# Will this change to a Trainium2 kernel pass its check?

The kernel runs 3 model parts in a row (ditl, mixerb, mamba370) on the 8 cores of one Trainium2 chip. It is written with Tile and Bass and kept as a source tree under src/, which a build step joins into one file. The check builds it, runs it in the instruction-level simulator with the race detector on, and compares the outputs with a reference. The source before the change passes.

## The change

~~~diff
--- a/src/common/consts.py
+++ b/src/common/consts.py
@@ -1,7 +1,7 @@
 import numpy as np
 from concourse import mybir
 ALU = mybir.AluOpType
-NEVER = -1e30
+NEVER = -(2.0**100)
 EPSILONS = (1e-6, 1e-5)
 def dram(nc):
     return nc.inline_tensor(np.eye(256, dtype=np.float32), name="const_eye")
--- a/src/common/memory_map.py
+++ b/src/common/memory_map.py
@@ -98,6 +98,7 @@
 _put("y0_rows_a", [128, 2, 1024], BF16, "fin", "end")
 _put("ht", [128, 2, 768], BF16, "tok0", "tok1", at=BUFFERS["w_mod_a"][0])
 _put("u", [128, 3, 768], BF16, "tok0", "tok1")
+_put("tu_root", [128, 2, 384], BF16, "tok0", "tok1")
 _put("x1m", [128, 2, 768], BF16, "tok0", "sum1")
 _put("xc", [128, 2, 768], BF16, "chan0", "chan1")
 _put("hidm", [128, 3, 256], BF16, "chan0", "chan1")
--- a/src/common/mlp.py
+++ b/src/common/mlp.py
@@ -1,23 +1,23 @@
 from concourse import mybir
 ACTF = mybir.ActivationFunctionType
 N = 256
-def up_gelu(prog, sec, w, tiles, hid, bias, banks, ready=None, free=()):
+def up_gelu(prog, sec, w, tiles, hid, bias, banks, ready=None):
     nc, pe, act = prog.nc, prog.pe, prog.act
     outs = [prog.banks.f32(banks[m])[:, 0:N] for m in range(hid.shape[1])]
-    last, done = len(tiles) - 1, {}
+    order = [k for k, _ in ready] if ready else list(range(len(tiles)))
+    done = {}
     def step(m, k):
-        inst = nc.tensor.matmul(outs[m], w[:, k, m * 128 : (m + 1) * 128], tiles[k], start=k == 0, stop=k == last)
-        if k == last:
+        inst = nc.tensor.matmul(outs[m], w[:, k, m * 128 : (m + 1) * 128], tiles[k], start=k == order[0], stop=k == order[-1])
+        if k == order[-1]:
             done[m] = pe.up(inst)
     if ready:
-        for k in range(last + 1):
-            pe.after(ready[k])
+        for k, mark in ready:
+            pe.after(mark)
             for m in range(len(outs)):
-                pe.after(free[m] if k == 0 and m < len(free) else None)
                 step(m, k)
     else:
         for m in range(len(outs)):
-            for k in range(last + 1):
+            for k in range(len(tiles)):
                 step(m, k)
     made = []
     for m, out in enumerate(outs):
--- a/src/mixerb/channel_mix.py
+++ b/src/mixerb/channel_mix.py
@@ -5,7 +5,7 @@
     sb = prog.sb
     hc, hid = sb("hc"), sb("hidm")
     bias = sb("col_b")[:, B_UP[block] : B_UP[block] + 3]
-    made = up_gelu(prog, sec, sb(f"cu{block}"), [hc[:, ft, :] for ft in range(FT)], hid, bias, UP_BANKS, ready, (None, None, copied[0]))
+    made = up_gelu(prog, sec, sb(f"cu{block}"), [hc[:, ft, :] for ft in range(FT)], hid, bias, UP_BANKS, ready)
     down_parts(prog, sec, sb(f"cd{block}"), hid, sb(f"partm{block}"), made, DOWN, free=(copied[0], copied[1], None, made[0]))
     idle.table(prog, "exp")
     sec.hold(prog.pe, hc)
--- a/src/mixerb/channel_norm.py
+++ b/src/mixerb/channel_norm.py
@@ -1,49 +1,50 @@
 from concourse import mybir
 from src.common import idle
-from src.common.norms import inverse_root, root_and_shift, stats_from
-from src.mixerb.config import B_C, B_TD, EPS, FT, G_C, HALF, MEAN, RSTD, SHIFT, TURN_BANKS, VAR, WARM_BANK, X1_PAIRS
+from src.common.norms import inverse_root, stats_from
+from src.mixerb.config import B_C, B_TD, EPS, G_C, HALF, MEAN, RSTD, TURN_BANKS, VAR, WARM_BANK, X1_PAIRS
 ALU, ACTF = mybir.AluOpType, mybir.ActivationFunctionType
+ORDER = (4, 5, 0, 1, 2, 3)
 def normalize(prog, sec, block, mixed):
     nc, sb, banks = prog.nc, prog.sb, prog.banks
     pe, act, dve = prog.pe, prog.act, prog.dve
     x1, xc, hc, st, col = sb("x1m"), sb("xc"), sb("hc"), sb("stat3"), sb("col_b")
     wide = [banks.wide(p, HALF) for p in X1_PAIRS]
     halves = lambda t, j: t[:, j, :].rearrange("p (n f) -> p n f", n=2)
-    stats = []
+    rooted = []
     for j in range(2):
+        s = st[:, j, :]
         dve.after(mixed[j])
-        stats.append(stats_from(prog, [wide[j][:, 0, :], wide[j][:, 1, :]], st[:, j, :]))
-        if j == 0:
-            s = st[:, 0, :]
-            root = inverse_root(prog, s[:, RSTD : RSTD + 1], s[:, VAR : VAR + 1], EPS, stats[0])
-    shift = root_and_shift(prog, st[:, 1, :], EPS)
-    dve.after(root)
-    normed = [dve.up(nc.vector.tensor_scalar(halves(xc, 0), wide[0], s[:, MEAN : MEAN + 1], s[:, RSTD : RSTD + 1], ALU.subtract, ALU.mult))]
-    td_bias = [col[:, B_TD[block] + j : B_TD[block] + j + 1] for j in range(2)]
-    copied = [dve.up(nc.vector.tensor_scalar(halves(x1, 0), wide[0], td_bias[0], None, ALU.add))]
-    s = st[:, 1, :]
-    act.after(shift)
-    normed.append(act.up(nc.scalar.activation(halves(xc, 1), wide[1], ACTF.Identity, bias=s[:, SHIFT : SHIFT + 1], scale=s[:, RSTD : RSTD + 1])))
+        m = stats_from(prog, [wide[j][:, 0, :], wide[j][:, 1, :]], s)
+        rooted.append(inverse_root(prog, s[:, RSTD : RSTD + 1], s[:, VAR : VAR + 1], EPS, m))
     idle.table(prog, "gelu")
     idle.keep_warm(prog, sec, WARM_BANK, 14)
+    place = lambda ft: (TURN_BANKS[ft // 4], ft % 4 * 256)
     for j in range(2):
-        pe.after(normed[j])
-        for ft in range(FT):
-            c = ft % 3 * 256 + j * 128
-            inst = nc.tensor.transpose(banks.b16(TURN_BANKS[ft // 3])[:, c : c + 128], xc[:, j, ft * 128 : (ft + 1) * 128], sb("ident")[:])
-            if ft == 2:
-                half = pe.up(inst)
-        whole = pe.up(inst)
-    made = []
-    for ft in range(FT):
-        src = banks.b16(TURN_BANKS[ft // 3])[:, ft % 3 * 256 : (ft % 3 + 1) * 256]
-        gain, bias = col[:, G_C[block] + ft : G_C[block] + ft + 1], col[:, B_C[block] + ft : B_C[block] + ft + 1]
-        dve.after(half if ft == 0 else whole if ft == 3 else None)
-        made.append(dve.up(nc.vector.tensor_scalar(hc[:, ft, :], src, gain, bias, ALU.mult, ALU.add)))
-    dve.after(normed[1])
-    copied.append(dve.up(nc.vector.tensor_scalar(halves(x1, 1), wide[1], td_bias[1], None, ALU.add)))
+        s = st[:, j, :]
+        dve.after(rooted[j])
+        pe.after(dve.up(nc.vector.tensor_scalar(halves(xc, j), wide[j], s[:, MEAN : MEAN + 1], s[:, RSTD : RSTD + 1], ALU.subtract, ALU.mult)))
+        for ft in ORDER:
+            bank, c = place(ft)
+            inst = nc.tensor.transpose(banks.b16(bank)[:, c + j * 128 : c + (j + 1) * 128], xc[:, j, ft * 128 : (ft + 1) * 128], sb("ident")[:])
+            if ft == ORDER[1]:
+                on_act = pe.up(inst)
+        turned = pe.up(inst)
+    act.after(on_act)
+    dve.after(turned)
+    made = {}
+    for ft in ORDER:
+        bank, c = place(ft)
+        src, scale, shift = banks.b16(bank)[:, c : c + 256], col[:, G_C[block] + ft : G_C[block] + ft + 1], col[:, B_C[block] + ft : B_C[block] + ft + 1]
+        if ft >= 4:
+            made[ft] = act.up(nc.scalar.activation(hc[:, ft, :], src, ACTF.Identity, bias=shift, scale=scale))
+        else:
+            made[ft] = dve.up(nc.vector.tensor_scalar(hc[:, ft, :], src, scale, shift, ALU.mult, ALU.add))
+    copied = []
+    for j in range(2):
+        bias = col[:, B_TD[block] + j : B_TD[block] + j + 1]
+        copied.append(dve.up(nc.vector.tensor_scalar(halves(x1, j), wide[j], bias, None, ALU.add)))
     sec.hold(pe, xc, sb("ident"))
     sec.hold(dve, xc, hc, col, x1, st, *banks.pairs)
-    sec.hold(act, xc, st, sb("eps"), *banks.pairs)
-    return made, copied
+    sec.hold(act, hc, col, st, sb("eps"), banks.pair(TURN_BANKS[0] // 2))
+    return [(ft, made[ft]) for ft in (0, 4, 1, 2, 5, 3)], copied
 
--- a/src/mixerb/config.py
+++ b/src/mixerb/config.py
@@ -9,6 +9,6 @@
 ROW_BANKS, X1_PAIRS, TURN_BANKS = (6, 7), (3, 0), (2, 3)
 WARM_ROWS = 0
 WARM_BANK = 4
-UP_BANKS, SUM_BANK = (4, 5, 6), 2
+UP_BANKS, SUM_BANK = (4, 5, 3), 2
 DOWN = ((7, (0, 1)), (0, (2, 3)), (1, (4,)), (4, (5,)))
 
--- a/src/mixerb/plan.py
+++ b/src/mixerb/plan.py
@@ -1,9 +1,9 @@
 from src.mixerb import channel_mix, channel_norm, sums, token_mix, token_norm
 def mix(prog, block, every):
     with prog.section(f"block{block}") as sec:
-        ready, read = token_norm.normalize(prog, sec, block, every)
+        ready, scaled = token_norm.normalize(prog, sec, block, every)
         token_mix.mix_bias(prog, sec, block)
-        mixed = token_mix.mix(prog, sec, block, every, ready, read)
+        mixed = token_mix.mix(prog, sec, block, every, ready, scaled)
         normed, copied = channel_norm.normalize(prog, sec, block, mixed)
         channel_mix.run(prog, sec, block, normed, copied)
     prog.exchange.scatter(f"partm{block}", prog.sb(f"partm{block}"))
--- a/src/mixerb/token_mix.py
+++ b/src/mixerb/token_mix.py
@@ -11,21 +11,20 @@
             for n in range(2):
                 nc.tensor.matmul(prog.banks.wide(m, HALF)[:, n, :], tu[:, j, m * 128 : (m + 1) * 128], bias[:, n * HALF : (n + 1) * HALF],
                                  start=j == 0, stop=False)
-def mix(prog, sec, block, every, ready, read):
+def mix(prog, sec, block, every, ready, scaled):
     nc, sb, banks = prog.nc, prog.sb, prog.banks
     pe, act = prog.pe, prog.act
-    h, u, tu, td = sb("ht"), sb("u"), sb(f"tu{block}"), sb(f"td{block}")
+    h, u, tu, td = sb("ht"), sb("u"), sb("tu_root"), sb(f"td{block}")
     sec.hold(pe, h, tu, td, u, every, sb("ident"))
     made = []
     up = lambda j, m, n: nc.tensor.matmul(banks.wide(m, HALF)[:, n, :], tu[:, j, m * 128 : (m + 1) * 128], h[:, j, n * HALF : (n + 1) * HALF],
                                           start=False, stop=j == 1)
-    pe.after(ready[0])
+    pe.after(ready[0], scaled)
     for m in range(3):
         for n in range(2):
             up(0, m, n)
-    pe.after(*read)
+    pe.after(ready[1])
     residual(prog, every, 0)
-    pe.after(ready[1])
     for m in range(3):
         up(1, m, 0)
         act.after(pe.up(up(1, m, 1)))
--- a/src/mixerb/token_norm.py
+++ b/src/mixerb/token_norm.py
@@ -3,30 +3,27 @@
 from src.common.norms import inverse_root, stats_from
 from src.common.store import turn_tile
 from src.mixerb.config import EPS, FT, HALF, MEAN, ROW_BANKS, RSTD, VAR, WARM_ROWS
-ALU = mybir.AluOpType
+ALU, ACTF = mybir.AluOpType, mybir.ActivationFunctionType
 D = FT * 128
 def normalize(prog, sec, block, every):
-    nc, sb, pe, dve = prog.nc, prog.sb, prog.pe, prog.dve
+    nc, sb, pe, act, dve = prog.nc, prog.sb, prog.pe, prog.act, prog.dve
     st, h, gain = sb("stat3"), sb("ht"), sb(f"g_t{block}")
     x = [prog.banks.b16(b)[:, 0:D] for b in ROW_BANKS]
     idle.keep_warm(prog, sec, WARM_ROWS, 10)
     turned = [pe.up(turn_tile(prog, prog.banks.b16(ROW_BANKS[j]), [every], j)) for j in range(2)]
-    rooted = []
+    ready = []
     for j in range(2):
         s = st[:, j, :]
         dve.after(turned[j])
         m = stats_from(prog, [x[j][:, 0:HALF], x[j][:, HALF:D]], s)
-        rooted.append(inverse_root(prog, s[:, RSTD : RSTD + 1], s[:, VAR : VAR + 1], EPS, m))
+        dve.after(m)
+        ready.append(dve.up(nc.vector.scalar_tensor_tensor(h[:, j, :], x[j], s[:, MEAN : MEAN + 1], gain[:], ALU.subtract, ALU.mult)))
+        act.after(inverse_root(prog, s[:, RSTD : RSTD + 1], s[:, VAR : VAR + 1], EPS, m))
+        scaled = act.up(nc.scalar.activation(sb("tu_root")[:, j, :], sb(f"tu{block}")[:, j, :], ACTF.Copy, scale=s[:, RSTD : RSTD + 1]))
     idle.table(prog, "gelu")
-    read, ready = [], []
-    for j in range(2):
-        s = st[:, j, :]
-        dve.after(rooted[j])
-        read.append(dve.up(nc.vector.tensor_scalar(h[:, j, :], x[j], s[:, MEAN : MEAN + 1], s[:, RSTD : RSTD + 1], ALU.subtract, ALU.mult)))
-        dve.after(read[j])
-        ready.append(dve.up(nc.vector.tensor_tensor(h[:, j, :], h[:, j, :], gain[:], ALU.mult)))
+    sec.hold(act, sb(f"tu{block}"), sb("tu_root"))
     sec.hold(pe, every, sb("ident"))
-    sec.hold(prog.act, st, sb("eps"))
+    sec.hold(act, st, sb("eps"))
     sec.hold(dve, st, h, gain)
-    return ready, read
+    return ready, scaled
 
~~~

## Review

Nothing has been printed yet beyond the change itself, which moves the token-norm scale into a new tile tu_root, reorders the channel-norm transposes and moves UP_BANKS to (4, 5, 3). Which files make up src/, and what are their paths?

~~~text
$ wc -l src/*
    1 src/NAME
  206 src/build.py
   27 src/common/arena.py
   14 src/common/banks.py
   48 src/common/consts.py
    4 src/common/elementwise.py
   34 src/common/exchange.py
    7 src/common/idle.py
   40 src/common/lanes.py
   13 src/common/loading.py
  145 src/common/memory_map.py
   57 src/common/mlp.py
   20 src/common/norms.py
   49 src/common/own_norm.py
   26 src/common/program.py
    9 src/common/softmax.py
   29 src/common/store.py
   28 src/common/stream.py
   59 src/ditl/attention.py
    8 src/ditl/config.py
   23 src/ditl/ffn.py
   28 src/ditl/finish.py
   20 src/ditl/fold.py
   35 src/ditl/loads.py
   46 src/ditl/mix.py
   51 src/ditl/mod.py
   38 src/ditl/norm1.py
    7 src/ditl/norm2.py
   27 src/ditl/own.py
   31 src/ditl/plan.py
   37 src/ditl/proj.py
   60 src/ditl/qkv.py
    8 src/main.py
   18 src/mamba370/config.py
   18 src/mamba370/conv.py
   62 src/mamba370/decay.py
   30 src/mamba370/loads.py
   52 src/mamba370/mixing.py
   22 src/mamba370/norm.py
   48 src/mamba370/out.py
   58 src/mamba370/plan.py
   35 src/mamba370/proj.py
   30 src/mamba370/setup.py
   12 src/mixerb/channel_mix.py
   48 src/mixerb/channel_norm.py
   13 src/mixerb/config.py
   20 src/mixerb/loads.py
   12 src/mixerb/plan.py
   28 src/mixerb/sums.py
   55 src/mixerb/token_mix.py
   31 src/mixerb/token_norm.py
   64 src/schedule.py
 1891 total
~~~

The listing gave src/common/lanes.py at 40 lines. How are holds, sections, semaphore counts and waits made in lanes.py?

~~~text
$ cat -n src/common/lanes.py | sed -n '1,40p'
1	from concourse import mybir
2	ENGINES = ("pe", "act", "dve", "pool")
3	class Lane:
4	    def __init__(self, tc, name, engine):
5	        self.name, self.eng, self.n = name, engine, 0
6	        self.sem = tc.alloc_semaphore("lane_" + name)
7	    def up(self, inst):
8	        inst.then_inc(self.sem, 1)
9	        self.n += 1
10	        return (self, self.n)
11	    def after(self, *marks):
12	        for m in marks:
13	            if m is not None:
14	                self.eng.wait_ge(m[0].sem, m[1])
15	class Section:
16	    def __init__(self, prog, name):
17	        self.prog, self.name, self.done, self.held = prog, name, {}, []
18	    def __enter__(self):
19	        for lane in self.prog.lanes:
20	            lane.n = 0
21	        self.guard = self.prog.tc.tile_critical(name=self.name, done=self.done)
22	        self.guard.__enter__()
23	        return self
24	    def free(self, mark, *tensors):
25	        self.done.setdefault((mark[0].sem, mark[1]), []).extend(t[:] for t in tensors)
26	    def hold(self, lane, *tensors):
27	        self.held.append((lane, tensors))
28	    def loaded(self, sem, count, *tensors):
29	        self.done.setdefault((sem, count), []).extend(t[:] for t in tensors)
30	    def __exit__(self, kind, value, trace):
31	        if kind is None:
32	            for lane, tensors in [h for h in self.held if h[0].n]:
33	                self.free((lane, lane.n), *tensors)
34	            for lane in self.prog.lanes:
35	                if lane.n:
36	                    self.done.setdefault((lane.sem, lane.n), [])
37	        return self.guard.__exit__(kind, value, trace)
38	def make_lanes(tc):
39	    nc = tc.nc
40	    return [Lane(tc, n, e) for n, e in zip(ENGINES, (nc.tensor, nc.scalar, nc.vector, nc.gpsimd))]
~~~

The listing also gave src/common/banks.py at 14 lines. How do banks.f32, banks.b16, banks.wide and banks.pair map onto PSUM, since UP_BANKS moves from bank 6 to bank 3?

~~~text
$ cat -n src/common/banks.py | sed -n '1,14p'
1	from concourse import mybir
2	F32, BF16 = mybir.dt.float32, mybir.dt.bfloat16
3	WORDS = 512
4	class Banks:
5	    def __init__(self, nc):
6	        self.pairs = [nc.alloc_psum_tensor(f"pair{i}", [128, 2 * WORDS], F32) for i in range(4)]
7	    def pair(self, i):
8	        return self.pairs[i]
9	    def f32(self, bank):
10	        return self.pairs[bank // 2][:, bank % 2 * WORDS : (bank % 2 + 1) * WORDS]
11	    def b16(self, bank):
12	        return self.f32(bank).bitcast(BF16)
13	    def wide(self, i, cols):
14	        return self.pairs[i][:].rearrange("p (b c) -> p b c", b=2)[:, :, :cols]
~~~

Which waits do up_gelu and down_parts take in the source before the change, and which banks do they write?

~~~text
$ cat -n src/common/mlp.py | sed -n '1,57p'
1	from concourse import mybir
2	ACTF = mybir.ActivationFunctionType
3	N = 256
4	def up_gelu(prog, sec, w, tiles, hid, bias, banks, ready=None, free=()):
5	    nc, pe, act = prog.nc, prog.pe, prog.act
6	    outs = [prog.banks.f32(banks[m])[:, 0:N] for m in range(hid.shape[1])]
7	    last, done = len(tiles) - 1, {}
8	    def step(m, k):
9	        inst = nc.tensor.matmul(outs[m], w[:, k, m * 128 : (m + 1) * 128], tiles[k], start=k == 0, stop=k == last)
10	        if k == last:
11	            done[m] = pe.up(inst)
12	    if ready:
13	        for k in range(last + 1):
14	            pe.after(ready[k])
15	            for m in range(len(outs)):
16	                pe.after(free[m] if k == 0 and m < len(free) else None)
17	                step(m, k)
18	    else:
19	        for m in range(len(outs)):
20	            for k in range(last + 1):
21	                step(m, k)
22	    made = []
23	    for m, out in enumerate(outs):
24	        act.after(done[m])
25	        made.append(act.up(nc.scalar.activation(hid[:, m, :], out, ACTF.Gelu_apprx_tanh, bias=bias[:, m : m + 1])))
26	    sec.hold(pe, w)
27	    for i, pair in enumerate(sorted({b // 2 for b in banks})):
28	        last = max(m for m in range(len(made)) if banks[m] // 2 == pair)
29	        sec.free(made[last], prog.banks.pair(pair))
30	    return made
31	def down_parts(prog, sec, w, hid, part, made, groups, whole=None, free=()):
32	    nc, pe, act, dve = prog.nc, prog.pe, prog.act, prog.dve
33	    last = hid.shape[1] - 1
34	    for m in range(last + 1):
35	        pe.after(made[m] if made else None)
36	        for i, (bank, tiles) in enumerate(groups):
37	            if m == 0 and i < len(free):
38	                pe.after(free[i])
39	            out = prog.banks.f32(bank)
40	            for k, ft in enumerate(tiles):
41	                inst = nc.tensor.matmul(out[:, k * N : (k + 1) * N], w[:, m, ft * 128 : (ft + 1) * 128], hid[:, m, :],
42	                                        start=m == 0 and k == 0, stop=m == last, skip_group_check=True)
43	            if m < last:
44	                continue
45	            ready = pe.up(inst)
46	            src = out[:, 0 : len(tiles) * N].rearrange("p (f r t) -> p f r t", f=len(tiles), r=8)
47	            dst = part[:, :, tiles[0] : tiles[-1] + 1, :].rearrange("p r f t -> p f r t")
48	            lane = (dve, act)[i % 2]
49	            lane.after(ready)
50	            lane.up(nc.vector.tensor_copy(dst, src) if lane is dve else nc.scalar.copy(dst, src))
51	            sec.hold(lane, prog.banks.pair(bank // 2), whole or part)
52	    sec.hold(pe, w, hid)
53	def add_up(prog, out, parts, begun=False):
54	    nc, pe = prog.nc, prog.pe
55	    for s in range(8):
56	        inst = nc.tensor.matmul(out, prog.sb("ident")[:], parts[:, s], start=s == 0 and not begun, stop=s == 7, skip_group_check=begun)
57	    return pe.up(inst)
~~~

These reads showed that f32(3)[:, 0:256] and b16(3)[:, 0:512] are the same bytes, and up_gelu at k == 0 now waits for ready[0]. Hazards: A, the m=2 matmul over turns 4 and 5 in bank 3, still read by ACT; B, tu_root reuse across blocks; C, UP and DOWN banks. What does channel_norm.py order before the change?

~~~text
$ cat -n src/mixerb/channel_norm.py | sed -n '1,48p'
1	from concourse import mybir
2	from src.common import idle
3	from src.common.norms import inverse_root, root_and_shift, stats_from
4	from src.mixerb.config import B_C, B_TD, EPS, FT, G_C, HALF, MEAN, RSTD, SHIFT, TURN_BANKS, VAR, WARM_BANK, X1_PAIRS
5	ALU, ACTF = mybir.AluOpType, mybir.ActivationFunctionType
6	def normalize(prog, sec, block, mixed):
7	    nc, sb, banks = prog.nc, prog.sb, prog.banks
8	    pe, act, dve = prog.pe, prog.act, prog.dve
9	    x1, xc, hc, st, col = sb("x1m"), sb("xc"), sb("hc"), sb("stat3"), sb("col_b")
10	    wide = [banks.wide(p, HALF) for p in X1_PAIRS]
11	    halves = lambda t, j: t[:, j, :].rearrange("p (n f) -> p n f", n=2)
12	    stats = []
13	    for j in range(2):
14	        dve.after(mixed[j])
15	        stats.append(stats_from(prog, [wide[j][:, 0, :], wide[j][:, 1, :]], st[:, j, :]))
16	        if j == 0:
17	            s = st[:, 0, :]
18	            root = inverse_root(prog, s[:, RSTD : RSTD + 1], s[:, VAR : VAR + 1], EPS, stats[0])
19	    shift = root_and_shift(prog, st[:, 1, :], EPS)
20	    dve.after(root)
21	    normed = [dve.up(nc.vector.tensor_scalar(halves(xc, 0), wide[0], s[:, MEAN : MEAN + 1], s[:, RSTD : RSTD + 1], ALU.subtract, ALU.mult))]
22	    td_bias = [col[:, B_TD[block] + j : B_TD[block] + j + 1] for j in range(2)]
23	    copied = [dve.up(nc.vector.tensor_scalar(halves(x1, 0), wide[0], td_bias[0], None, ALU.add))]
24	    s = st[:, 1, :]
25	    act.after(shift)
26	    normed.append(act.up(nc.scalar.activation(halves(xc, 1), wide[1], ACTF.Identity, bias=s[:, SHIFT : SHIFT + 1], scale=s[:, RSTD : RSTD + 1])))
27	    idle.table(prog, "gelu")
28	    idle.keep_warm(prog, sec, WARM_BANK, 14)
29	    for j in range(2):
30	        pe.after(normed[j])
31	        for ft in range(FT):
32	            c = ft % 3 * 256 + j * 128
33	            inst = nc.tensor.transpose(banks.b16(TURN_BANKS[ft // 3])[:, c : c + 128], xc[:, j, ft * 128 : (ft + 1) * 128], sb("ident")[:])
34	            if ft == 2:
35	                half = pe.up(inst)
36	        whole = pe.up(inst)
37	    made = []
38	    for ft in range(FT):
39	        src = banks.b16(TURN_BANKS[ft // 3])[:, ft % 3 * 256 : (ft % 3 + 1) * 256]
40	        gain, bias = col[:, G_C[block] + ft : G_C[block] + ft + 1], col[:, B_C[block] + ft : B_C[block] + ft + 1]
41	        dve.after(half if ft == 0 else whole if ft == 3 else None)
42	        made.append(dve.up(nc.vector.tensor_scalar(hc[:, ft, :], src, gain, bias, ALU.mult, ALU.add)))
43	    dve.after(normed[1])
44	    copied.append(dve.up(nc.vector.tensor_scalar(halves(x1, 1), wide[1], td_bias[1], None, ALU.add)))
45	    sec.hold(pe, xc, sb("ident"))
46	    sec.hold(dve, xc, hc, col, x1, st, *banks.pairs)
47	    sec.hold(act, xc, st, sb("eps"), *banks.pairs)
48	    return made, copied
~~~

Hazard A stands open on bank 3. What are the bank constants and statistic columns in src/mixerb/config.py before the change?

~~~text
$ cat -n src/mixerb/config.py | sed -n '1,13p'
1	EPS = 1e-6
2	FT = 6
3	OWN = 32
4	HALF = 384
5	BLOCKS = (0, 1)
6	G_C, B_C, B_UP, B_DN, B_TU = (0, 12), (6, 18), (24, 27), (30, 36), (42, 45)
7	B_TD = (74, 76)
8	MEAN, VAR, RSTD, SHIFT = 12, 13, 14, 16
9	ROW_BANKS, X1_PAIRS, TURN_BANKS = (6, 7), (3, 0), (2, 3)
10	WARM_ROWS = 0
11	WARM_BANK = 4
12	UP_BANKS, SUM_BANK = (4, 5, 6), 2
13	DOWN = ((7, (0, 1)), (0, (2, 3)), (1, (4,)), (4, (5,)))
~~~

What does channel_mix.py do between the channel norm and up_gelu that might add a wait of the tensor engine?

~~~text
$ cat -n src/mixerb/channel_mix.py | sed -n '1,12p'
1	from src.common import idle
2	from src.common.mlp import down_parts, up_gelu
3	from src.mixerb.config import B_UP, DOWN, FT, UP_BANKS
4	def run(prog, sec, block, ready, copied):
5	    sb = prog.sb
6	    hc, hid = sb("hc"), sb("hidm")
7	    bias = sb("col_b")[:, B_UP[block] : B_UP[block] + 3]
8	    made = up_gelu(prog, sec, sb(f"cu{block}"), [hc[:, ft, :] for ft in range(FT)], hid, bias, UP_BANKS, ready, (None, None, copied[0]))
9	    down_parts(prog, sec, sb(f"cd{block}"), hid, sb(f"partm{block}"), made, DOWN, free=(copied[0], copied[1], None, made[0]))
10	    idle.table(prog, "exp")
11	    sec.hold(prog.pe, hc)
12	    sec.hold(prog.act, sb("col_b"), hid)
~~~

channel_mix.py adds no wait before up_gelu, and the channel-norm and config lines leave the bank 3 overlap of hazard A without a wait. Which docs/ lines say when a race is reported?

~~~text
$ grep -rnE '[Rr]ace (detector|condition)|RaceCondition|happens.before|data race' docs
(library or docs, not printed)
~~~

Hazard B needs the section entry rule; which docs/ lines describe tile_critical, its entry waits and its done argument?

~~~text
$ grep -rnE 'tile_critical|done=' docs
(library or docs, not printed)
~~~

For hazard A, the grep for races pointed to memories/02-psum.md lines 189 and 206: what exactly does the detector hold unordered on one bank, and does it turn on bytes?

~~~text
$ cat -n docs/trainium-docs/memories/02-psum.md | sed -n '183,225p'
(library or docs, not printed)
~~~

The grep for tile_critical pointed to programming-models/02-tile.md lines 118 to 160 on critical sections with done. For hazard B, does a section's first access to a listed tensor wait until the earlier section's values for it are reached?

~~~text
$ cat -n docs/trainium-docs/programming-models/02-tile.md | sed -n '116,165p'
(library or docs, not printed)
~~~

02-psum.md says the detector reports unordered accesses of two engines to one bank and quadrant whatever their bytes; 02-tile.md says that Tile puts no waits between a section body's own instructions, and, for done=, it lists among what Tile does (beside a list of duties that stay with the kernel, true listed values among them) that an instruction of the body waits for what came before on its own tensors, and that a later instruction whose order rests on how the body used a listed tile waits for the value listed for that tile, which answers hazard B. Does the run report the bank 3 conflict of hazard A?

## Verdict

1. The change moves up_gelu's third output from bank 6 to bank 3 (UP_BANKS), drops free, and leaves turns 4 and 5, without turn 3, in bank 3 with ACT reading them.
2. Before: bank 6 was guarded by copied[0], and DVE read every turn.
3. A, bank 3: place(4) and place(5) are columns 0 to 512 of b16(3), the bytes of f32(3)[:, 0:256]. up_gelu takes the marks in order 0, 4, 1, 2, 5, 3. At k=0 the tensor engine waits for made[0] of DVE, then issues m=0, 1 and 2. The m=2 matmul, with start, writes bank 3 before the waits for made[4] and made[5]. made[0] follows turned and rooted, not the ACT reads; channel_mix.py adds no wait. Fires.
4. B, tu_root: scaled is the last ACT mark of token_norm.normalize and orders the matmuls that read tu_root; across blocks, both holds list it, so by the done= rule of 02-tile.md block 1's write of it waits for block 0's values. Closed.
5. C, DOWN: copied[0], copied[1] and made[0] guard banks 7, 0 and 4; bank 1 follows copied[1] on the same engine. Closed.
6. A weighs most: likely a PSUM conflict between ACT and the tensor engine.

Forecast: data race.

## The check

~~~text
tile_stack_ditl_mixerb_mamba370.py: 50 modules, 1734 lines
E   concourse.bass_interp.WorkerRaceCondition: Worker process crashed during simulation: 1 (exit code 1), 2 (exit code 1), 3 (exit code 1), 4 (exit code 1), 5 (exit code 1), 6 (exit code 1), 7 (exit code 1), 8 (exit code 1)
E   Worker 1 raised bass_rust.PsumBankConflict: PSUM bank conflict (core 0): PE WRITE(pair1) and the earlier Activation READ(pair1) both use PSUM bank 3, partitions 0-31, and nothing orders them: the earlier instruction is Activation instruction #72 and engine PE is only synchronized with Activation instructions through #70. Two engines may not access one 2048-byte PSUM bank within the same 32-partition quadrant at the same time, reads included and whether or not their bytes overlap (here partitions 0-127 on Activation and 0-127 on PE): the bank is one single-ported RAM per partition and the hardware does not arbitrate. On trn2 the NEFF runs to completion and NRT reports TRAINIUM_NC_ERROR_TYPE_PSUM_COLLISION (NRT_EXEC_COMPLETED_WITH_ERR, code 1004), a colliding read can return corrupted data and a colliding Activation or DVE write is mostly dropped; measured for every pairing of a PE write, an Activation read or write and a DVE read or write in one block, clean across quadrants and across banks. Order the two with a semaphore wait, or put them on different banks. (neuron-cc's schedul
E   Prior Instruction I-1644 : ACT Activation out=[dt.bfloat16@timed_kernel/hc_195_set+1280:[[1536, 128], [1, 256]]] in=[dt.bfloat16@pair1_set+1280:[[2048, 128], [1, 256]], dt.float32@timed_kernel/col_b_111_set+11:[[78, 128], [1, 1]], dt.float32@timed_kernel/col_b_111_set+5:[[78, 128], [1, 1]], 0] func=ActivationFunctionType.Identity  update:S[lane_act]++1 layer=timed_kernel
E   Current Instruction I-1654 :  PE Matmult out=[dt.float32@pair1_set+512:[[1024, 128], [1, 256]]] in=[dt.bfloat16@timed_kernel/hc_195_set:[[1536, 128], [1, 256]], dt.bfloat16@timed_kernel/cu0_140_set+256:[[2304, 128], [1, 128]]] start_tensor_calc=True stop_tensor_calc=False tile_size=(128, 128) tile_position=(0, 0)  layer=timed_kernel
E   Prior READ AP: PhysicalAccessPattern(ap=[[2048, 128], [1, 256]], offset=1280, dtype=dt.bfloat16, dynamic_ap_info=None, memref='pair1', memsetref='pair1_set', shape_register=None, bass_ap=None)
E   Current WRITE AP: PhysicalAccessPattern(ap=[[1024, 128], [1, 256]], offset=512, dtype=dt.float32, dynamic_ap_info=None, memref='pair1', memsetref='pair1_set', shape_register=None, bass_ap=None)
E   Prior Instruction Traceback:
E     File "test_sim_stack_ditl_mixerb_mamba370.py", line 1161, in test_tile_stack_ditl_mixerb_mamba370
E       _rtest()
E     File "test_sim_stack_ditl_mixerb_mamba370.py", line 867, in test_tile_stack_ditl_mixerb_mamba370
E       _ret = tile_stack_ditl_mixerb_mamba370_kernel(tc, ins, outs)
E     File "src/main.py:8, in tile_stack_ditl_mixerb_mamba370_kernel
E       schedule__run(tc, ins, outs)
E     File "src/schedule.py:34, in schedule__run
E       mixerb_plan__mix(prog, 0, sb("y0_all_b"))
E     File "src/mixerb/plan.py:7, in mixerb_plan__mix
E       normed, copied = mixerb_channel_norm__normalize(prog, sec, block, mixed)
E     File "src/mixerb/channel_norm.py:39, in mixerb_channel_norm__normalize
E       made[ft] = act.up(nc.scalar.activation(hc[:, ft, :], src, mixerb_channel_norm__ACTF.Identity, bias=shift, scale=scale))
E   Current Instruction Traceback:
E     File "test_sim_stack_ditl_mixerb_mamba370.py", line 1161, in test_tile_stack_ditl_mixerb_mamba370
E       _rtest()
E     File "test_sim_stack_ditl_mixerb_mamba370.py", line 867, in test_tile_stack_ditl_mixerb_mamba370
E       _ret = tile_stack_ditl_mixerb_mamba370_kernel(tc, ins, outs)
E     File "src/main.py:8, in tile_stack_ditl_mixerb_mamba370_kernel
E       schedule__run(tc, ins, outs)
E     File "src/schedule.py:34, in schedule__run
E       mixerb_plan__mix(prog, 0, sb("y0_all_b"))
E     File "src/mixerb/plan.py:8, in mixerb_plan__mix
E       mixerb_channel_mix__run(prog, sec, block, normed, copied)
E     File "src/mixerb/channel_mix.py:8, in mixerb_channel_mix__run
E       made = common_mlp__up_gelu(prog, sec, sb(f"cu{block}"), [hc[:, ft, :] for ft in range(mixerb_config__FT)], hid, bias, mixerb_config__UP_BANKS, ready)
E     File "src/common/mlp.py:17, in common_mlp__up_gelu
E       step(m, k)
E     File "src/common/mlp.py:10, in step
E       inst = nc.tensor.matmul(outs[m], w[:, k, m * 128 : (m + 1) * 128], tiles[k], start=k == order[0], stop=k == order[-1])
E   (The other workers' errors are in this exception's `raised`, and on stderr.)
1 failed
~~~

## Finding the cause

The run answers that hazard A fired: the tensor engine's write of pair1 at word 512 in bank 3 conflicts with the ACT read of turn 5, with ACT known only through #70 against #72. Does taking made[5] first in the order put both ACT reads before the m=2 matmul's first write of bank 3?

The message names PSUM bank 3: the Matmult at mlp.py line 10 writes pair1 from word 512 while Activation #72 (channel_norm.py line 39, turn 5 at bf16 offset 1,280) is unordered, since PE knows ACT only through #70. UP_BANKS (4, 5, 3) puts output m=2 on bank 3, where place(4) and place(5) put the turns that ACT reads. up_gelu takes the returned order (0, 4, 1, 2, 5, 3), so at k=0 it waits for made[0] of DVE and then starts m=2. The waits for made[4] and made[5] come after that write. The change set this off in config.py line 12 with the order in the return of channel_norm.py. Taking 5 first makes the opening wait cover made[4] and made[5], because one lane counts both in order.

~~~diff
--- a/src/mixerb/channel_norm.py
+++ b/src/mixerb/channel_norm.py
@@ -46,5 +46,5 @@
     sec.hold(pe, xc, sb("ident"))
     sec.hold(dve, xc, hc, col, x1, st, *banks.pairs)
     sec.hold(act, hc, col, st, sb("eps"), banks.pair(TURN_BANKS[0] // 2))
-    return [(ft, made[ft]) for ft in (0, 4, 1, 2, 5, 3)], copied
+    return [(ft, made[ft]) for ft in (5, 4, 0, 1, 2, 3)], copied
 
~~~

The check likely passes: the first matmul waits for made[5], which follows made[4] on the ACT lane, so both reads of bank 3 are ordered before its overwrite. Start and stop follow order[0] and order[-1], so the sums keep all six terms.

~~~text
tile_stack_ditl_mixerb_mamba370.py: 50 modules, 1734 lines
Relative error of output 0 in the simulator: 2.345e-03
Relative error of output 1 in the simulator: 5.205e-03
Relative error of output 2 in the simulator: 6.756e-03
1 passed
~~~

## Why

In src/mixerb/config.py the change moved up_gelu's third output to bank 3, where the changed channel_norm.py keeps turns 4 and 5 for ACT to read. With the marks in the order 0, 4, 1, 2, 5, 3, the tensor engine waited for DVE's made[0] and started that output before its waits for made[4] and made[5]. The run raised PsumBankConflict: ACT instruction #72, reading turn 5, was unordered, since PE knew ACT only through #70. Changing that order alone to 5, 4, 0, 1, 2, 3 made the check pass.

In mixerb before the change and in the version that passed, the tensor engine waited for the last earlier read of the third output's bank (copied[0] for bank 6, made[5] for bank 3) before that output's first matmul; in the failing version the wait for made[5] came after it.

Read before the verdict: src/common/lanes.py:1-40, src/common/banks.py:1-14, src/common/mlp.py:1-57, src/mixerb/channel_norm.py:1-48, src/mixerb/config.py:1-13, src/mixerb/channel_mix.py:1-12, docs/trainium-docs/memories/02-psum.md:183-225, docs/trainium-docs/programming-models/02-tile.md:116-165.
